# Will this change to a Trainium2 kernel pass its check?

The kernel runs 3 model parts in a row (gemma1b, dsv2, olmo1) on the 8 cores of one Trainium2 chip. It is written with Tile and Bass and kept as a source tree under src/, which a build step joins into one file. The check builds it, runs it in the instruction-level simulator with the race detector on, and compares the outputs with a reference. The source before the change passes.

## The change

~~~diff
--- a/src/common/ffn.py
+++ b/src/common/ffn.py
@@ -98,6 +98,12 @@
         for _ in range(count):
             last = env.nc.tensor.matmul(bank[:, :512], env.c.ident[:, :], weights[:, 0, :512], start=True, stop=True)
         s.pe.up(last)
+def lower_waiting(nc, s, outs, depth, down, hidden, place, columns):
+    for n in outs:
+        bank, at = place(n)
+        for k in range(depth):
+            last = nc.tensor.matmul(bank[:, at : at + columns], down(n, k), hidden(k), start=k == 0, stop=k == depth - 1)
+    return s.pe.up(last)
 def in_halves(split, first, second):
     return lambda n: first[:, :, n, :] if n < split else second[:, :, n - split, :]
 def fold(nc, pe, ident, into, parts):
--- a/src/dsv2/attn_out.py
+++ b/src/dsv2/attn_out.py
@@ -8,8 +8,8 @@
     t = z - a
     parts, n = ((m.sums0, m.sums1), SPLIT) if second else ((m.sumsx,), TILES)
     xg, sq, out = (m.xgb, m.sqb, m.h2b) if second else (m.xga, m.sqa, m.h2a)
-    banks = (b[7], b[5]) if second else (b[7],)
-    uses = [*parts, m.x1, sq, xg, m.rs, out, m.y0a, c.ident, c.ones, c.gain, c.eps, b[6], *banks] + [m.hall2a, m.ha] * second
+    banks, sums = ((b[7], b[5]), b[6]) if second else ((b[0],), b[1])
+    uses = [*parts, m.x1, sq, xg, m.rs, out, m.y0a, c.ident, c.ones, c.gain, c.eps, sums, *banks] + [m.hall2a, m.ha] * second
     with lanes.section("dsv2.attn_out", uses) as s:
         pe, act, dve = s.pe, s.act, s.dve
         s.warm()
@@ -32,8 +32,8 @@
         for k in range(TILES):
             if k % n == 0:
                 nc.tensor.wait_ge(act.sem, squared[k // n])
-            last = nc.tensor.matmul(b[6][:, :t], c.ones[:, :], sq[:, k, :], start=k == 0, stop=k == TILES - 1)
-        root = norms.root(nc, s, m.rs[:, a:z], b[6][:, :t], c.eps[:, 2:3], (pe, pe.up(last)))
+            last = nc.tensor.matmul(sums[:, :t], c.ones[:, :], sq[:, k, :], start=k == 0, stop=k == TILES - 1)
+        root = norms.root(nc, s, m.rs[:, a:z], sums[:, :t], c.eps[:, 2:3], (pe, pe.up(last)))
         if second:
             s.free(dve, ffn_pack(nc, s, m), m.ha)
         nc.vector.wait_ge(act.sem, root)
--- a/src/dsv2/latent.py
+++ b/src/dsv2/latent.py
@@ -19,8 +19,8 @@
         high = dve.up(nc.vector.tensor_copy(m.lat[:, HIGH], b[7][:, :OWN]))
         nc.vector.wait_ge(dve.sem, high)
         sums = dve.up(nc.vector.tensor_tensor(m.lat[:, LOW], b[7][:, :OWN], m.lat[:, HIGH], ALU.subtract))
+        beside[1](s)
         first = norms.root(nc, s, m.rs[:], b[7][:, :OWN], c.eps[:, 4:5], (dve, sums), scale=1.0 / 2048)
-        beside[1](s)
         nc.vector.wait_ge(act.sem, first)
         nc.vector.wait_ge(pe.sem, raw)
         dve.up(nc.vector.tensor_tensor(m.lat[:, ROTARY], b[5][:, :OWN], m.rs[:], ALU.mult))
--- a/src/dsv2/scores.py
+++ b/src/dsv2/scores.py
@@ -1,8 +1,8 @@
 from src.common import softmax
 from src.common.arena import half
-def run(env, m):
+def run(env, m, beside):
     nc, lanes, c, b = env.nc, env.lanes, env.c, env.banks
-    with lanes.section("dsv2.scores", [m.q, m.rsq, m.kn, m.kr, m.sm, m.p, m.pt, m.st, m.v, c.mask2, c.ident, *b[:6]]) as s:
+    with lanes.section("dsv2.scores", [m.q, m.rsq, m.kn, m.kr, m.sm, m.p, m.pt, m.st, m.v, c.mask2, c.ident, *b[:6], *beside[0]]) as s:
         pe, act, dve = s.pe, s.act, s.dve
         groups, turned = [], []
         for i in range(4):
@@ -10,6 +10,7 @@
             nc.tensor.matmul(b[i][:, :256], m.q[:, h, q], m.kn[:, h, :], start=True, stop=False)
             full = pe.up(nc.tensor.matmul(b[i][:, :256], m.q[:, 2, q], m.kr[:, h, :], start=False, stop=True))
             groups.append((b[i][:, :256], c.mask2[:, i % 2, :], m.sm[:, i, :], m.p[:, i, :], m.st[:, 4 * i : 4 * i + 4], full))
+        beside[1](s)
         counts = softmax.exps(nc, s, groups, lambda i: m.rsq[:, i % 2 : i % 2 + 1])
         def mix(h):
             nc.tensor.wait_ge(dve.sem, turned[h])
--- a/src/gemma1b/ffn.py
+++ b/src/gemma1b/ffn.py
@@ -6,6 +6,7 @@
 ROWS = [rows for _, rows in HIDDEN_TILES]
 MORE = 8 * (OWN - FIRST)
 WAIT = {0: (0, 1), 1: (2, 3), 2: (4, 5), 4: (6,)}
+LOWER_WAIT = (6, 7)
 def _weights(m):
     gate = lambda i, k: m.gate[:, k, AT[i] : AT[i] + ROWS[i]]
     return gate, lambda i, k: m.up0[:, k, AT[i] : AT[i] + ROWS[i]] if k < LATE else m.up1[:, k - LATE, AT[i] : AT[i] + ROWS[i]]
@@ -14,10 +15,11 @@
         nc, s, banks, tiles, TILES, *_weights(m), moving,
         ACT.Gelu_apprx_tanh, lambda i: m.act[:, i, :], lambda i: hid[: ROWS[i], i, :], columns,
     )
+def _down(m):
+    return lambda n, k: m.down0[: ROWS[k], k, 128 * n : 128 * n + 128] if n < SPLIT else m.down1[: ROWS[k], k, 128 * (n - SPLIT) : 128 * (n - SPLIT) + 128]
 def _lower(nc, s, m, banks, outs, hid, out, ready, columns, halves=None, between=None):
-    down = lambda n, k: m.down0[: ROWS[k], k, 128 * n : 128 * n + 128] if n < SPLIT else m.down1[: ROWS[k], k, 128 * (n - SPLIT) : 128 * (n - SPLIT) + 128]
     ffn.lower(
-        nc, s, banks, outs, len(ROWS), down,
+        nc, s, banks, outs, len(ROWS), _down(m),
         lambda k: hid[: ROWS[k], k, :], ready,
         out, columns, lambda bank: bank.rearrange("p (c t) -> p c t", c=8), halves, between,
     )
@@ -39,8 +41,18 @@
     groups = [(env.banks[b], tiles, ROWS[tiles[-1]]) for b, tiles in WAIT.items()]
     with env.lanes.section("gemma.leave", [m.act, m.hidb, *(bank for bank, _, _ in groups)]) as s:
         ffn.leave_waiting(env.nc, s, groups, MORE, ACT.Gelu_apprx_tanh, m.act, lambda tiles: m.hidb[:, tiles[0] : tiles[-1] + 1, :])
-def lower_piece(env, m, first, last):
-    nc, lanes, b = env.nc, env.lanes, env.banks
-    with lanes.section("gemma.lower", [m.hidb, (m.down0, m.down1)[first // SPLIT], (m.down0, m.down1)[(last - 1) // SPLIT], m.partb, *b[3 : 3 + min(3, last - first)]]) as s:
-        _lower(nc, s, m, b[3:6], range(first, last), m.hidb, lambda n: m.partb[:, :, n, :], (), MORE)
+def lower_waiting(env, m):
+    banks = [env.banks[i] for i in LOWER_WAIT]
+    work = lambda s: ffn.lower_waiting(env.nc, s, range(len(banks) * 4), len(ROWS), _down(m), lambda k: m.hidb[: ROWS[k], k, :], lambda n: (banks[n // 4], MORE * (n % 4)), MORE)
+    return (m.hidb, m.down0, m.down1, *banks), work
+def leave_lower(env, m):
+    nc, banks = env.nc, [env.banks[i] for i in LOWER_WAIT]
+    first = 4 * len(banks)
+    with env.lanes.section("gemma.leave", [m.hidb, m.down1, m.partb, *banks, env.banks[3]]) as s:
+        wide = lambda bank, n: bank[:, : MORE * n].rearrange("p (n c t) -> p c n t", n=n, c=8)
+        s.act.up(nc.scalar.copy(m.partb[:, :, 0:4, :], wide(banks[0], 4)))
+        s.dve.up(nc.vector.tensor_copy(m.partb[:, :, 4:8, :], wide(banks[1], 4)))
+        last = ffn.lower_waiting(nc, s, range(first, TILES), len(ROWS), _down(m), lambda k: m.hidb[: ROWS[k], k, :], lambda n: (env.banks[3], MORE * (n - first)), MORE)
+        nc.scalar.wait_ge(s.pe.sem, last)
+        s.act.up(nc.scalar.copy(m.partb[:, :, first:, :], wide(env.banks[3], TILES - first)))
 
--- a/src/schedule.py
+++ b/src/schedule.py
@@ -139,7 +139,7 @@
         d_keys.rotary(env, d)
         d_keys.run(env, d)
     env.nc.gpsimd.tensor_copy(env.c.y0t[:, :, :OWN], d.y0a[:])
-    d_scores.run(env, d)
+    d_scores.run(env, d, g_ffn.lower_waiting(env, g))
 def dsv2_out(env, d, g, o):
     stream = env.stream
     with Round(env.tc, [d.sumsx[:], d.sums0[:], d.sums1[:], d.hall2a[:], d.hall2b[:], g.sumsb[:]]) as r:
@@ -149,14 +149,13 @@
         r.scatter(1, d.part0[:])
         d_mix.products(env, d, 1)
         r.scatter(2, d.part1[:])
-        g_ffn.lower_piece(env, g, 0, 4)
         d_attn_out.run(env, d, False)
         r.gather(3, d.h2a[:])
-        g_ffn.lower_piece(env, g, 4, 9)
+        g_ffn.leave_lower(env, g)
         r.scatter(5, g.partb[:])
         d_attn_out.run(env, d, True)
         r.gather(4, d.h2b[:])
-        stream.sent(env.lanes, [g.pause])
+        stream.sent(env.lanes, arrived=[d.hall2b])
         env.nc.scalar.preload_act_table_set(SILU)
         d_ffn.lift(env, d)
 def dsv2_ffn(env, d, g, o):
~~~

## Review

The diff replaces gemma's lower_piece, moves the matmuls of outputs 0 to 7 into the scores section, and calls stream.sent with arrived=. This look asks where these names are defined and called in src/, and which files hold sections, streams and pauses.

~~~text
$ grep -rnE 'lower_piece|leave_waiting|lower_waiting|def sent|\.sent\(|def section|g\.pause|\.pause\b|arrived|hall2b|partb' src
src/gemma1b/plan.py:58:    "partb": (A, [128, 8, 9, 16], BF16),
src/gemma1b/ffn.py:38:def leave_waiting(env, m):
src/gemma1b/ffn.py:41:        ffn.leave_waiting(env.nc, s, groups, MORE, ACT.Gelu_apprx_tanh, m.act, lambda tiles: m.hidb[:, tiles[0] : tiles[-1] + 1, :])
src/gemma1b/ffn.py:42:def lower_piece(env, m, first, last):
src/gemma1b/ffn.py:44:    with lanes.section("gemma.lower", [m.hidb, (m.down0, m.down1)[first // SPLIT], (m.down0, m.down1)[(last - 1) // SPLIT], m.partb, *b[3 : 3 + min(3, last - first)]]) as s:
src/gemma1b/ffn.py:45:        _lower(nc, s, m, b[3:6], range(first, last), m.hidb, lambda n: m.partb[:, :, n, :], (), MORE)
src/schedule.py:67:        stream.sent(env.lanes)
src/schedule.py:80:        stream.sent(env.lanes, arrived=[g.ysums0, g.ysums1])
src/schedule.py:86:        stream.sent(env.lanes, arrived=[g.hall])
src/schedule.py:114:        stream.sent(env.lanes)
src/schedule.py:128:        g_ffn.leave_waiting(env, g)
src/schedule.py:134:        stream.sent(env.lanes)
src/schedule.py:145:    with Round(env.tc, [d.sumsx[:], d.sums0[:], d.sums1[:], d.hall2a[:], d.hall2b[:], g.sumsb[:]]) as r:
src/schedule.py:152:        g_ffn.lower_piece(env, g, 0, 4)
src/schedule.py:155:        g_ffn.lower_piece(env, g, 4, 9)
src/schedule.py:156:        r.scatter(5, g.partb[:])
src/schedule.py:159:        stream.sent(env.lanes, [g.pause])
src/schedule.py:184:        env.stream.sent(env.lanes)
src/schedule.py:196:        env.stream.sent(env.lanes)
src/schedule.py:203:        d_ffn.lower_piece(env, d, 0, 4)
src/schedule.py:205:        d_ffn.lower_piece(env, d, 4, 9)
src/schedule.py:206:        r.scatter(3, d.partb0[:])
src/schedule.py:207:        d_ffn.lower_piece(env, d, 9, 14, o_scores.products(env, o, each=4))
src/schedule.py:209:        d_ffn.lower_piece(env, d, 14, 16)
src/schedule.py:210:        r.scatter(4, d.partb1[:])
src/schedule.py:226:               d.hidb, d.partb0, d.partb1, o.k0, o.k1, o.k2, o.k3, o.v, o.wq, o.wk, o.wv, *env.banks[:6])
src/common/stream.py:7:    def sent(self, lanes, pause=(), arrived=()):
src/common/stream.py:9:        if arrived:
src/common/stream.py:10:            pool.keepalive_nop([pool.lower_ap(t[:]) for t in arrived])
src/common/order.py:105:    def section(self, name, uses):
src/common/ffn.py:41:def leave_waiting(nc, s, groups, columns, act_fn, act, hidden):
src/dsv2/plan.py:52:    "hall2b": (A + 4864, [128, 8, 16, 26], BF16),
src/dsv2/plan.py:61:    "partb0": (A + 37920, [128, 8, 8, 26], BF16),
src/dsv2/plan.py:62:    "partb1": (A + 41248, [128, 8, 8, 26], BF16),
src/dsv2/ffn.py:61:        with env.lanes.section("dsv2.pack_more", [m.hall2b, out]) as s:
src/dsv2/ffn.py:63:            s.dve.up(env.nc.vector.tensor_copy(out[:].rearrange("p n (c t) -> p c n t", c=8), m.hall2b[:, :, tiles, :]))
src/dsv2/ffn.py:70:def lower_piece(env, m, first, last, beside=((), lambda s: None)):
src/dsv2/ffn.py:72:    parts, downs = (m.partb0, m.partb1), (m.down0, m.down1)
~~~

The grep gave the calls of gemma's lower_piece in src/schedule.py lines 152 and 155, and the definitions of section in src/common/order.py line 105 and of sent in src/common/stream.py line 7. This look at src/common/order.py asks how a section guards its tiles and banks, and what the free method and semaphore counts do.

~~~text
$ cat -n src/common/order.py | sed -n '55,134p'
55	        self.marks.append({**self.known, self: self.n})
56	        return self.n
57	class Section:
58	    def __init__(self, tc, engines, name, sems, uses):
59	        self.tc, self.engines, self.name, self.uses, self.done = tc, engines, name, list(uses), {}
60	        self.lines = {e: Line(self, sems[e]) for e in ENGINES}
61	        self.early = set()
62	    def __enter__(self):
63	        self.pe, self.act, self.dve, self.pool = self.lines.values()
64	        self.ctx = self.tc.tile_critical(name=self.name, done=self.done)
65	        self.ctx.__enter__()
66	        self.engines.section = self
67	        return self
68	    def free(self, line, count, *tensors):
69	        self.done.setdefault((line.sem, count), []).extend(t[:] for t in tensors)
70	        self.early |= {id(t) for t in tensors}
71	    def warm(self):
72	        self.pool.up(self.tc.nc.gpsimd.nop())
73	    def tick(self, line):
74	        engine = getattr(self.engines, next(ENGINES[e] for e in ENGINES if self.lines[e] is line))
75	        engine.wait_ge(line.sem, line.n)
76	        line.up(engine.nop())
77	    def _users(self, name):
78	        users = [(line, line.last[name]) for line in self.lines.values() if name in line.last]
79	        users = users or [(line, line.n) for line in self.lines.values() if line.n]
80	        for line, n in users:
81	            if all(line.marks[n].get(other, 0) >= m for other, m in users):
82	                return [(line, n)]
83	        return users
84	    def __exit__(self, *exc):
85	        self.engines.section = None
86	        if exc[0] is None:
87	            for name in ENGINES.values():
88	                getattr(self.engines, name).flush()
89	            named = set(self.done)
90	            for t in self.uses:
91	                for line, n in self._users(t[:].tensor.name) if id(t) not in self.early else ():
92	                    while (line.sem, n) in named and n < line.n:
93	                        n += 1
94	                    self.done.setdefault((line.sem, n), []).append(t[:])
95	            for line in self.lines.values():
96	                assert not line.open, (self.name, line.open)
97	                if line.n:
98	                    self.done.setdefault((line.sem, line.n), [])
99	        return self.ctx.__exit__(*exc)
100	class Lanes:
101	    RING = 4
102	    def __init__(self, tc, engines):
103	        self.tc, self.engines, self.turn = tc, engines, 0
104	        self.sets = [{e: tc.alloc_semaphore(f"lane_{e}{i}") for e in ENGINES} for i in range(self.RING)]
105	    def section(self, name, uses):
106	        sems = self.sets[self.turn % self.RING]
107	        self.turn += 1
108	        return Section(self.tc, self.engines, name, sems, uses)
~~~

The same grep pointed to src/schedule.py lines 114 to 159. This look asks in which order the sections, sends, pauses and rounds stand around the moved matmuls.

~~~text
$ cat -n src/schedule.py | sed -n '90,169p'
90	def gemma_ffn(env, g, d, pid):
91	    stream = env.stream
92	    stream.gate()
93	    down0, down1 = g_layer.lower_loads(env, g)
94	    more = d_layer.attention_loads(env, d, pid)
95	    stream.run((down0, down1, more["w_kv"], [more["w_lift"]], [more["w_q"]], more["w_o"]))
96	    d_ffn.prepare(env, d.gate0, d.gate1, d.up0)
97	    d_keys.prepare(env, d)
98	    d_layer.scale_lift(env, d)
99	    tensors, keys, queries = d_layer.folds(env, d)
100	    def late(s, i):
101	        if i < 5:
102	            keys(s, range(2 * i, min(2 * i + 2, GEMMA_TILES)))
103	        else:
104	            queries(s, [i - 5])
105	        if i == 4:
106	            env.nc.scalar.preload_act_table_set(LOG_EXP)
107	    g_ffn.first(env, g, tensors, late)
108	def dsv2_attention(env, d, g, o):
109	    nc, tc, stream = env.nc, env.tc, env.stream
110	    lifts = d_layer.lift_loads(env, d)
111	    with Round(tc, [g.sumsa0[:], g.sumsa1[:], d.yall[:], d.latall[:]]) as r:
112	        r.scatter(0, g.parta0[:])
113	        r.scatter(1, g.parta1[:])
114	        stream.sent(env.lanes)
115	        stream.gate()
116	        stream.batch(lifts[0])
117	        d_layer.fold_more(env, d, range(*FOLDED))
118	        g_ffn.lift_waiting(env, g, 0, 1, 2)
119	        g_fold.start(env, g, 0)
120	        g_fold.start(env, g, 1)
121	        g_fold.finish(env, g, False, d.y0a)
122	        g_ffn.lift_waiting(env, g, 3)
123	        r.gather(2, d.y0a[:])
124	        tensors, _, queries = d_layer.folds(env, d)
125	        d_latent.own(env, d, (tensors, lambda s: queries(s, range(FOLDED[1], GEMMA_TILES))))
126	        g_ffn.lift_waiting(env, g, 4, 5, 6)
127	        nc.scalar.preload_act_table_set(GELU)
128	        g_ffn.leave_waiting(env, g)
129	        d_ffn.prepare(env, d.up1)
130	        d_ffn.prepare_lower(env, d)
131	        nc.scalar.preload_act_table_set(LOG_EXP)
132	        d_latent.tile(env, d)
133	        r.gather(3, d.lat[:], "R p f -> S p R f")
134	        stream.sent(env.lanes)
135	        stream.gate()
136	        stream.run([load] for load in lifts[1:4])
137	        d_queries.products(env, d)
138	        d_queries.turn(env, d)
139	        d_keys.rotary(env, d)
140	        d_keys.run(env, d)
141	    env.nc.gpsimd.tensor_copy(env.c.y0t[:, :, :OWN], d.y0a[:])
142	    d_scores.run(env, d)
143	def dsv2_out(env, d, g, o):
144	    stream = env.stream
145	    with Round(env.tc, [d.sumsx[:], d.sums0[:], d.sums1[:], d.hall2a[:], d.hall2b[:], g.sumsb[:]]) as r:
146	        d_mix.start(env, d)
147	        r.scatter(0, d.partx[:])
148	        d_mix.products(env, d, 0)
149	        r.scatter(1, d.part0[:])
150	        d_mix.products(env, d, 1)
151	        r.scatter(2, d.part1[:])
152	        g_ffn.lower_piece(env, g, 0, 4)
153	        d_attn_out.run(env, d, False)
154	        r.gather(3, d.h2a[:])
155	        g_ffn.lower_piece(env, g, 4, 9)
156	        r.scatter(5, g.partb[:])
157	        d_attn_out.run(env, d, True)
158	        r.gather(4, d.h2b[:])
159	        stream.sent(env.lanes, [g.pause])
160	        env.nc.scalar.preload_act_table_set(SILU)
161	        d_ffn.lift(env, d)
162	def dsv2_ffn(env, d, g, o):
163	    stream = env.stream
164	    stream.gate()
165	    stream.run(d_layer.lower_loads(env, d))
166	    more = o_layer.loads(env, o)
167	    stream.run((more["k"][:2], more["k"][2:]))
168	    env.nc.scalar.preload_act_table_set(LOG_EXP)
169	    g_fold.start(env, g)
~~~

The first grep gave sent at src/common/stream.py line 7, where an arrived list leads to a keepalive_nop. This look asks what the pause argument did that the arrived argument does not do, and on which engine each stands.

~~~text
$ cat -n src/common/stream.py | sed -n '1,60p'
1	class Stream:
2	    DEPTH = 8
3	    def __init__(self, tc):
4	        self.tc, self.turn = tc, 0
5	        self.sems = [tc.alloc_semaphore(f"stream{i}") for i in range(self.DEPTH)]
6	        self.left, self.ticks, self.need = tc.alloc_semaphore("left"), 0, 0
7	    def sent(self, lanes, pause=(), arrived=()):
8	        pool = self.tc.nc.gpsimd
9	        if arrived:
10	            pool.keepalive_nop([pool.lower_ap(t[:]) for t in arrived])
11	        with lanes.section("sent", list(pause[:1])) as s:
12	            s.pool.up(self.tc.nc.gpsimd.nop())
13	            for t in pause:
14	                self.tc.nc.gpsimd.wait_ge(s.pool.sem, s.pool.n)
15	                s.pool.up(self.tc.nc.gpsimd.memset(t[:], 0.0))
16	            self.tc.nc.gpsimd.nop().then_inc(self.left, 1)
17	        self.ticks += 1
18	    def gate(self):
19	        self.need = self.ticks
20	    def batch(self, *loads, queue=None):
21	        queue = queue or self.tc.nc.sync
22	        sem = self.sems[self.turn % self.DEPTH]
23	        loads = list(loads)
24	        tensors = list({id(load[0]): load[0] for load in loads}.values())
25	        with self.tc.tile_critical(name=f"load{self.turn}", done={(sem, 16 * len(loads)): [t[:] for t in tensors]}):
26	            if self.need:
27	                queue.wait_ge(self.left, self.need)
28	                self.need = 0
29	            for tensor, source, *dst in loads:
30	                queue.dma_start(dst[0] if dst else tensor[:], source).then_inc(sem, 16)
31	        self.turn += 1
32	    def run(self, batches):
33	        for loads in batches:
34	            self.batch(*loads)
35	def pieces(tensor, source, cuts, dst=None):
36	    dst = tensor[:] if dst is None else dst
37	    edges = [0, *cuts, source.shape[1]]
38	    return [(tensor, source[:, a:z, :], dst[:, a:z, :]) for a, z in zip(edges, edges[1:])]
~~~

src/common/stream.py lines 7 to 16 showed that the pause tiles get a memset on gpsimd, while arrived tiles get a keepalive_nop ahead of the section. Banks 6 and 7 must now hold results from the scores section until gemma.leave. This look asks which banks src/dsv2/mix.py, whose calls stand between, writes.

~~~text
$ cat -n src/dsv2/mix.py | sed -n '1,45p'
1	from src.common import ffn
2	from src.dsv2.config import FIRST, OWN, SPLIT
3	def start(env, m):
4	    nc, c, b = env.nc, env.c, env.banks
5	    uses = [m.mixa, m.mixb, m.wo, m.partx, b[0], b[1], b[2], b[3]]
6	    with env.lanes.section("dsv2.mix", uses) as s:
7	        pe, act, dve = s.pe, s.act, s.dve
8	        s.warm()
9	        wide = lambda ap: ap.rearrange("p (c t) -> p c t", c=8)
10	        ready = []
11	        for out, tokens in ((m.mixa, slice(0, FIRST)), (m.mixb, slice(FIRST, OWN))):
12	            for h in range(2):
13	                ready.append(dve.up(nc.vector.tensor_copy(wide(out[:, h, :]), wide(b[h][:, :256])[:, :, tokens])))
14	        nc.tensor.wait_ge(dve.sem, ready[1])
15	        for i in range(2):
16	            bank = b[2 + i]
17	            for j in range(8):
18	                for k in range(2):
19	                    at = 128 * (8 * i + j)
20	                    last = nc.tensor.matmul(bank[:, 48 * j : 48 * j + 48], m.wo[:, k, at : at + 128], m.mixa[:, k, :], start=k == 0, stop=k == 1)
21	            full = pe.up(last)
22	            dst, got = m.partx[:, :, 8 * i : 8 * i + 8, :], bank[:, :384].rearrange("p (n c t) -> p c n t", n=8, c=8)
23	            if i:
24	                nc.vector.wait_ge(pe.sem, full)
25	                s.free(dve, dve.up(nc.vector.tensor_copy(dst, got)), m.partx)
26	            else:
27	                nc.scalar.wait_ge(pe.sem, full)
28	                s.free(act, act.up(nc.scalar.copy(dst, got)), m.partx)
29	        s.free(dve, ready[3], m.mixa, m.mixb)
30	        s.tick(act)
31	        s.tick(dve)
32	def products(env, m, half):
33	    b = env.banks
34	    part, banks = (m.part0, m.part1)[half], ([b[4], b[5], b[0], b[1]], b[2:6])[half]
35	    with env.lanes.section("dsv2.products", [m.mixb, m.wo, part, *banks]) as s:
36	        s.warm()
37	        ffn.lower(
38	            env.nc, s, banks, range(SPLIT * half, SPLIT * half + SPLIT), 2,
39	            lambda n, k: m.wo[:, k, 128 * n : 128 * n + 128],
40	            lambda k: m.mixb[:, k, :], (),
41	            lambda n: part[:, :, n - SPLIT * half, :], 8 * (OWN - FIRST), lambda bank: bank.rearrange("p (c t) -> p c t", c=8), sent=part,
42	        )
~~~

The callers are known from src/schedule.py lines 108 to 161. This look asks where the memory offsets in src/gemma1b/plan.py stand, those of down0, down1 and pause among them.

~~~text
$ grep -rnE . src/gemma1b/plan.py
1:from src.common.arena import BF16, CONST, F32, WEIGHT as W, WORK as A
2:TABLE = {
3:    "wk0": (W, [128, 4, 256], BF16),
4:    "wk1": (W + 2048, [128, 5, 256], BF16),
5:    "wv": (W + 4608, [128, 9, 256], BF16),
6:    "wq": (W + 9216, [128, 9, 256], BF16),
7:    "wo": (W + 13824, [128, 2, 1152], BF16),
8:    "gate": (W + 22080, [128, 9, 864], BF16),
9:    "up0": (W + 37632, [128, 4, 864], BF16),
10:    "up1": (W + 44544, [128, 5, 864], BF16),
11:    "down0": (W + 53184, [128, 7, 640], BF16),
12:    "down1": (W + 62144, [128, 7, 512], BF16),
13:    "xo": (A, [128, 1152], BF16),
14:    "xt": (A + 2304, [128, 9, 48], F32),
15:    "sq": (A + 4032, [128, 9, 48], BF16),
16:    "xg": (A + 4896, [128, 9, 48], F32),
17:    "rs": (A + 49600, [128, 48], F32),
18:    "kprod": (A + 6624, [128, 4, 48], F32),
19:    "ksq": (A + 7392, [128, 2, 48], BF16),
20:    "krs": (A + 7584, [128, 48], F32),
21:    "kvo": (A + 7776, [128, 4, 48], BF16),
22:    "kvall": (A + 8160, [128, 8, 4, 48], BF16),
23:    "xgo": (A + 11232, [128, 9, 48], BF16),
24:    "xq": (W + 69312, [128, 2, 1152], BF16),
25:    "sqq": (W + 73920, [128, 9, 192], BF16),
26:    "xgq": (A + 20544, [128, 9, 192], BF16),
27:    "vt": (A + 47008, [128, 2, 384], BF16),
28:    "v": (A + 43168, [128, 3, 256], BF16),
29:    "qprod": (A + 15168, [128, 4, 192], F32),
30:    "qsq": (A + 18240, [128, 2, 192], BF16),
31:    "rq": (A + 19008, [128, 2], F32),
32:    "rs2": (A + 19072, [128, 48], F32),
33:    "pause": (W + 79744, [128, 1024], BF16),
34:    "qt": (A + 19776, [128, 2, 192], BF16),
35:    "sm": (A + 20544, [128, 2, 384], F32),
36:    "p": (A + 23616, [128, 2, 384], BF16),
37:    "qraw": (A + 25920, [128, 2, 192], F32),
38:    "kraw": (A + 27456, [128, 2, 48], F32),
39:    "pt": (A + 28224, [128, 3, 192], BF16),
40:    "st": (A + 29376, [128, 16], F32),
(65 lines in all)
~~~

The first grep pointed to src/dsv2/plan.py lines 52 to 62 for hall2b and its base. This look asks which bytes the dsv2 tiles occupy.

~~~text
$ cat -n src/dsv2/plan.py | sed -n '1,80p'
1	from src.common.arena import BF16, CONST, F32, WEIGHT as W, WORK as A
2	TABLE = {
3	    "wk": (W + 69312, [128, 16, 192], BF16),
4	    "wq": (W + 87744, [128, 16, 384], BF16),
5	    "wqr": (W + 100032, [128, 9, 128], BF16),
6	    "lift": (W + 104128, [128, 4, 512], BF16),
7	    "wo": (W + 108224, [128, 2, 2048], BF16),
8	    "gate0": (W + 116480, [128, 5568], BF16),
9	    "gate1": (W + 127616, [128, 5568], BF16),
10	    "up0": (W, [128, 5568], BF16),
11	    "up1": (W + 11136, [128, 5568], BF16),
12	    "down0": (W + 22272, [128, 6, 1024], BF16),
13	    "down1": (W + 34560, [128, 6, 1024], BF16),
14	    "wtmp": (A + 39712, [128, 2, 384], F32),
15	    "sel": (A + 39712, [128, 128], F32),
16	    "y0a": (CONST + 5536, [128, 9, 32], BF16),
17	    "yall": (W + 138752, [128, 8, 9, 32], BF16),
18	    "rsq": (A + 53952, [128, 2], F32),
19	    "xga": (A + 13280, [128, 16, 6], F32),
20	    "xgb": (A + 13664, [128, 16, 26], F32),
21	    "sq": (A + 15328, [128, 9, 32], BF16),
22	    "sqa": (A + 15328, [128, 16, 6], BF16),
23	    "sqb": (A + 15520, [128, 16, 26], BF16),
24	    "rs": (A + 15904, [128, 32], F32),
25	    "lat": (A + 17440, [128, 224], BF16),
26	    "latall": (A + 28896, [128, 8, 224], BF16),
27	    "lsq": (A + 13280, [128, 4, 256], BF16),
28	    "lrs": (A + 17888, [128, 256], F32),
29	    "rsl": (A + 53984, [128, 2], F32),
30	    "mixa": (A + 18720, [128, 2, 48], BF16),
31	    "mixb": (A + 18912, [128, 2, 208], BF16),
32	    "q": (A + 32480, [128, 3, 256], BF16),
33	    "kn": (A + 34016, [128, 2, 256], BF16),
34	    "kr": (A + 16352, [128, 2, 256], BF16),
35	    "v": (A + 36064, [128, 2, 256], BF16),
36	    "t": (A + 47008, [128, 2, 256], F32),
37	    "kt": (A + 20736, [128, 2, 256], F32),
38	    "sm": (W + 146944, [128, 4, 256], F32),
39	    "st": (A + 53888, [128, 16], F32),
40	    "p": (W + 138752, [128, 4, 256], BF16),
41	    "pt": (W + 144896, [128, 2, 2, 256], BF16),
42	    "partx": (A + 37088, [128, 8, 16, 6], BF16),
43	    "part0": (A + 38624, [128, 8, 8, 26], BF16),
44	    "part1": (A + 41952, [128, 8, 8, 26], BF16),
45	    "sumsx": (A + 22848, [128, 8, 16, 6], BF16),
46	    "sums0": (A + 24384, [128, 8, 8, 26], BF16),
47	    "sums1": (A + 27712, [128, 8, 8, 26], BF16),
48	    "x1": (A + 32480, [128, 16, 32], F32),
49	    "h2a": (A + 16352, [128, 16, 6], BF16),
50	    "h2b": (A + 16544, [128, 16, 26], BF16),
51	    "hall2a": (A + 3328, [128, 8, 16, 6], BF16),
52	    "hall2b": (A + 4864, [128, 8, 16, 26], BF16),
53	    "ha": (A + 17504, [128, 16, 48], BF16),
54	    "hb0": (A + 37088, [128, 8, 208], BF16),
55	    "hb1": (A + 40416, [128, 8, 208], BF16),
56	    "act": (A + 34560, [128, 3, 208], F32),
57	    "hida": (A + 19744, [128, 6, 48], BF16),
58	    "hidb": (A, [128, 6, 208], BF16),
59	    "parta": (A + 23232, [128, 8, 16, 6], BF16),
60	    "sumsa": (A + 24768, [128, 8, 16, 6], BF16),
61	    "partb0": (A + 37920, [128, 8, 8, 26], BF16),
62	    "partb1": (A + 41248, [128, 8, 8, 26], BF16),
63	    "sumsb0": (A + 44576, [128, 8, 8, 26], BF16),
64	    "sumsb1": (A + 47904, [128, 8, 8, 26], BF16),
65	    "y1t": (A + 51232, [128, 16, 32], BF16),
66	    "nat0": (A + 23232, [128, 1024], BF16),
67	    "nat1": (A + 20736, [128, 1024], BF16),
68	}
~~~

src/dsv2/mix.py showed banks 0 to 5 only, and partb starts at A. Banks 6 and 7 now cross src/dsv2/mix.py and attn_out, and lanes have a ring of four semaphore sets. This look asks where lib/concourse names tile_critical together with semaphores or done.

~~~text
$ grep -rnE 'def tile_critical|critical.*(sem|clear|done)|done.*(sem|critical)|(clear|reset|reuse).*critical' lib/concourse
(library or docs, not printed)
~~~

src/dsv2/plan.py showed lat at A plus 17440 and rs at A plus 15904. The latent hunk in the diff moves beside ahead of norms.root. This look asks how src/dsv2/latent.py waits on pe and which banks and tiles root reads.

~~~text
$ cat -n src/dsv2/latent.py | sed -n '1,60p'
1	from src.common import norms
2	from src.common.consts import ALU
3	from src.dsv2.config import GEMMA_TILES as G, OWN, TILES
4	SHARE = 512 * 1e-6 / 2048
5	LATENT, ROTARY, HIGH, LOW = slice(0, 128), *(slice(128 + OWN * i, 128 + OWN * (i + 1)) for i in range(3))
6	def own(env, m, beside):
7	    nc, lanes, c, b = env.nc, env.lanes, env.c, env.banks
8	    uses = [m.y0a, m.sq, m.rs, m.lat, c.ones, c.eps, b[5], b[7], *beside[0]]
9	    with lanes.section("dsv2.own", uses) as s:
10	        pe, act, dve = s.pe, s.act, s.dve
11	        squared = act.up(norms.squares(nc, m.sq[:], m.y0a[:]))
12	        for at in (0, 64):
13	            for k in range(G):
14	                last = nc.tensor.matmul(b[5][at : at + 64, :OWN], m.wk[:, k, 128:], m.y0a[:, k, :], start=k == 0, stop=k == G - 1)
15	        raw = pe.up(last)
16	        nc.tensor.wait_ge(act.sem, squared)
17	        total = pe.up(norms.total(nc, c.ones, b[7][:, :OWN], lambda k: m.sq[:, k % G, :], TILES))
18	        nc.vector.wait_ge(pe.sem, total)
19	        high = dve.up(nc.vector.tensor_copy(m.lat[:, HIGH], b[7][:, :OWN]))
20	        nc.vector.wait_ge(dve.sem, high)
21	        sums = dve.up(nc.vector.tensor_tensor(m.lat[:, LOW], b[7][:, :OWN], m.lat[:, HIGH], ALU.subtract))
22	        first = norms.root(nc, s, m.rs[:], b[7][:, :OWN], c.eps[:, 4:5], (dve, sums), scale=1.0 / 2048)
23	        beside[1](s)
24	        nc.vector.wait_ge(act.sem, first)
25	        nc.vector.wait_ge(pe.sem, raw)
26	        dve.up(nc.vector.tensor_tensor(m.lat[:, ROTARY], b[5][:, :OWN], m.rs[:], ALU.mult))
27	def tile(env, m):
28	    nc, c, bank = env.nc, env.c, env.banks[6]
29	    with env.lanes.section("dsv2.latent", [m.yall, m.wk, m.lat, m.sel, c.pos, bank]) as s:
30	        s.warm()
31	        for k in range(G):
32	            last = nc.tensor.matmul(bank[:, :256], m.wk[:, k, :128], m.yall[:, :, k, :], start=k == 0, stop=k == G - 1)
33	        nc.vector.wait_ge(s.pe.sem, s.pe.up(last))
34	        first = s.dve.up(nc.vector.tensor_scalar(m.sel[:], bank[:, :128], c.pos[:, 6:7], None, ALU.mult))
35	        nc.vector.wait_ge(s.dve.sem, first)
36	        s.free(s.dve, s.dve.up(nc.vector.scalar_tensor_tensor(m.lat[:, LATENT], bank[:, 128:256], c.pos[:, 7:8], m.sel[:], ALU.mult, ALU.add)), m.lat)
37	        s.tick(s.dve)
~~~

src/schedule.py line 140 calls d_keys.run; the end of the Round opened at line 111 and a gpsimd copy at line 141 stand between it and the scores section, which now also takes banks 6 and 7. This look asks which banks and sections src/dsv2/keys.py uses there.

~~~text
$ cat -n src/dsv2/keys.py | sed -n '1,60p'
1	from src.common import norms
2	from src.common.consts import ACT, ALU
3	from src.dsv2.config import LATENT_TILES as L, OWN
4	from src.dsv2.latent import HIGH, LATENT, LOW, ROTARY, SHARE
5	def rotary(env, m):
6	    nc, c, b = env.nc, env.c, env.banks
7	    with env.lanes.section("dsv2.rotary", [m.latall, m.kr, m.kt, c.turn32, c.cos2, c.sin2, b[1]]) as s:
8	        pe, dve, pool = s.pe, s.dve, s.pool
9	        wide, order = (lambda ap: ap.rearrange("p (c j) -> p c j", c=8)), (lambda ap: ap.rearrange("p (j c) -> p c j", c=8))
10	        raw = m.latall[:, :, ROTARY]
11	        swapped = pe.up(nc.tensor.matmul(b[1][:, :256], c.turn32[:, :], raw, start=True, stop=True))
12	        with_cos = pool.up(nc.gpsimd.tensor_tensor(wide(m.kt[:, 0, :]), raw, order(c.cos2[:]), ALU.mult))
13	        nc.vector.wait_ge(pe.sem, swapped)
14	        t = dve.up(nc.vector.tensor_tensor(wide(m.kt[:, 1, :]), wide(b[1][:, :256]), order(c.sin2[:]), ALU.mult))
15	        nc.vector.wait_ge(dve.sem, t)
16	        nc.vector.wait_ge(pool.sem, with_cos)
17	        for h in range(2):
18	            rows = slice(64 * h, 64 * h + 64)
19	            dve.up(nc.vector.tensor_tensor(m.kr[rows, h, :], m.kt[rows, 0, :], m.kt[rows, 1, :], ALU.add))
20	def prepare(env, m):
21	    env.nc.gpsimd.memset(m.kr[:], 0.0)
22	def run(env, m):
23	    nc, c, b = env.nc, env.c, env.banks
24	    made, sums, columns, values = (b[2], b[4]), b[3], b[0], (b[5], b[6])
25	    uses = [m.latall, m.lsq, m.lrs, m.rsl, m.rsq, m.lift, m.kn, m.v, c.ones, c.eps, *made, sums, columns, *values, b[7]]
26	    with env.lanes.section("dsv2.keys", uses) as s:
27	        pe, act, dve = s.pe, s.act, s.dve
28	        slots = lambda first, last: m.latall[:, first:last, LATENT]
29	        into = m.lsq[:].rearrange("p n (i t) -> p (n i) t", i=2)
30	        squared = act.up(norms.squares(nc, into, slots(0, 8)))
31	        for r in range(8):
32	            rows = slice(OWN * (r % 4), OWN * (r % 4) + OWN)
33	            for term in (HIGH, LOW):
34	                last = nc.tensor.matmul(b[7][rows, r // 4 : r // 4 + 1], m.latall[0:1, r, term], c.ones[0:1, 0:1], start=term is HIGH, stop=term is LOW)
35	        turned = pe.up(last)
36	        fulls = []
37	        for h in range(2):
38	            for n in range(L):
39	                last = nc.tensor.matmul(made[h][:, :256], m.lift[:, n, 256 * h : 256 * h + 128], slots(2 * n, 2 * n + 2), start=n == 0, stop=n == L - 1)
40	            fulls.append(pe.up(last))
41	        nc.tensor.wait_ge(act.sem, squared)
42	        total = pe.up(norms.total(nc, c.ones, sums[:, :256], lambda n: m.lsq[:, n, :], L))
43	        for i in range(2):
44	            for n in range(L):
45	                last = nc.tensor.matmul(columns[:, i : i + 1], m.lsq[:, n, 128 * i : 128 * i + 128], c.ones[:, 0:1], start=n == 0, stop=n == L - 1)
46	        flipped = pe.up(last)
47	        ready = []
48	        for i in range(2):
49	            for n in range(L):
50	                w = m.lift[:, n, :].rearrange("p (h e) -> p h e", h=2)[:, :, 128:256]
51	                last = nc.tensor.matmul(values[i][:, :256], m.latall[:, 2 * n + i, LATENT], w, start=n == 0, stop=n == L - 1)
52	            ready.append(pe.up(last))
53	        wide = lambda ap: ap.rearrange("p (c j) -> p c j", c=8)
54	        nc.vector.wait_ge(pe.sem, turned)
55	        share = dve.up(nc.vector.tensor_scalar(m.rsl[:], b[7][:, 0:2], SHARE, None, ALU.mult))
56	        nc.vector.wait_ge(pe.sem, total)
57	        both = dve.up(nc.vector.scalar_tensor_tensor(wide(m.lrs[:]), m.latall[:, :, HIGH], SHARE, wide(sums[:, :256]), ALU.mult, ALU.add))
58	        root = norms.root(nc, s, m.lrs[:], m.lrs[:], c.eps[:, 3:4], (dve, both))
59	        nc.vector.wait_ge(pe.sem, flipped)
60	        nc.vector.wait_ge(dve.sem, share)
~~~

src/dsv2/keys.py lines 24 to 25 list banks 6 and 7, and src/dsv2/latent.py line 22 reads bank 7 in root. This look asks who else in dsv2 writes or reads banks.

~~~text
$ grep -rnE 'banks|\bb\[|bank\b.*=' src/dsv2
src/dsv2/latent.py:7:    nc, lanes, c, b = env.nc, env.lanes, env.c, env.banks
src/dsv2/latent.py:8:    uses = [m.y0a, m.sq, m.rs, m.lat, c.ones, c.eps, b[5], b[7], *beside[0]]
src/dsv2/latent.py:14:                last = nc.tensor.matmul(b[5][at : at + 64, :OWN], m.wk[:, k, 128:], m.y0a[:, k, :], start=k == 0, stop=k == G - 1)
src/dsv2/latent.py:17:        total = pe.up(norms.total(nc, c.ones, b[7][:, :OWN], lambda k: m.sq[:, k % G, :], TILES))
src/dsv2/latent.py:19:        high = dve.up(nc.vector.tensor_copy(m.lat[:, HIGH], b[7][:, :OWN]))
src/dsv2/latent.py:21:        sums = dve.up(nc.vector.tensor_tensor(m.lat[:, LOW], b[7][:, :OWN], m.lat[:, HIGH], ALU.subtract))
src/dsv2/latent.py:22:        first = norms.root(nc, s, m.rs[:], b[7][:, :OWN], c.eps[:, 4:5], (dve, sums), scale=1.0 / 2048)
src/dsv2/latent.py:26:        dve.up(nc.vector.tensor_tensor(m.lat[:, ROTARY], b[5][:, :OWN], m.rs[:], ALU.mult))
src/dsv2/latent.py:28:    nc, c, bank = env.nc, env.c, env.banks[6]
src/dsv2/latent.py:32:            last = nc.tensor.matmul(bank[:, :256], m.wk[:, k, :128], m.yall[:, :, k, :], start=k == 0, stop=k == G - 1)
src/dsv2/mix.py:4:    nc, c, b = env.nc, env.c, env.banks
src/dsv2/mix.py:5:    uses = [m.mixa, m.mixb, m.wo, m.partx, b[0], b[1], b[2], b[3]]
src/dsv2/mix.py:13:                ready.append(dve.up(nc.vector.tensor_copy(wide(out[:, h, :]), wide(b[h][:, :256])[:, :, tokens])))
src/dsv2/mix.py:16:            bank = b[2 + i]
src/dsv2/mix.py:20:                    last = nc.tensor.matmul(bank[:, 48 * j : 48 * j + 48], m.wo[:, k, at : at + 128], m.mixa[:, k, :], start=k == 0, stop=k == 1)
src/dsv2/mix.py:22:            dst, got = m.partx[:, :, 8 * i : 8 * i + 8, :], bank[:, :384].rearrange("p (n c t) -> p c n t", n=8, c=8)
src/dsv2/mix.py:33:    b = env.banks
src/dsv2/mix.py:34:    part, banks = (m.part0, m.part1)[half], ([b[4], b[5], b[0], b[1]], b[2:6])[half]
src/dsv2/mix.py:35:    with env.lanes.section("dsv2.products", [m.mixb, m.wo, part, *banks]) as s:
src/dsv2/mix.py:38:            env.nc, s, banks, range(SPLIT * half, SPLIT * half + SPLIT), 2,
src/dsv2/mix.py:41:            lambda n: part[:, :, n - SPLIT * half, :], 8 * (OWN - FIRST), lambda bank: bank.rearrange("p (c t) -> p c t", c=8), sent=part,
src/dsv2/queries.py:6:    nc, b = env.nc, env.banks
src/dsv2/queries.py:7:    with env.lanes.section("dsv2.queries", [m.yall, m.wq, m.wqr, *(b[i] for i in BANK.values())]) as s:
src/dsv2/queries.py:11:                last = nc.tensor.matmul(b[BANK[n]][:, :256], w, m.yall[:, :, k, :], start=k == 0, stop=k == G - 1)
src/dsv2/queries.py:14:    nc, c, b = env.nc, env.c, env.banks
src/dsv2/queries.py:15:    uses = [m.q, m.t, c.turn32, c.cos2, c.sin2, b[0], *(b[i] for i in BANK.values())]
src/dsv2/queries.py:19:        got = act.up(nc.scalar.activation(m.q[:, 2, :], b[BANK[2]][:, :256], ACT.Copy, scale=SCALE))
src/dsv2/queries.py:21:        swapped = pe.up(nc.tensor.matmul(b[0][:, :256], c.turn32[:, :], m.q[:, 2, :], start=True, stop=True))
src/dsv2/queries.py:25:        t = dve.up(nc.vector.tensor_tensor(wide(m.t[:, 1, :]), wide(b[0][:, :256]), order(c.sin2[:]), ALU.mult))
src/dsv2/queries.py:27:            act.up(nc.scalar.activation(m.q[:, n, :], b[BANK[n]][:, :256], ACT.Copy, scale=SCALE))
src/dsv2/output.py:6:    c, banks, nat = env.c, env.banks[2:4], (m.nat0, m.nat1)[half]
src/dsv2/output.py:7:    with env.lanes.section("dsv2.rows", [m.y1t, c.ident, nat, *banks]) as s:
src/dsv2/output.py:8:        leave.rows(env.nc, s, banks, c.ident, lambda k: m.y1t[:, SPLIT * half + k, :], OWN, SPLIT, nat, each=SPLIT // 2)
src/dsv2/fold.py:9:        y = bank[:, : n * t].rearrange("p (n t) -> p n t", n=n)
src/dsv2/fold.py:13:    _run(env, m, "dsv2.fold", m.sumsa, slice(0, TILES), 0, FIRST, env.banks[5])
src/dsv2/fold.py:16:    _run(env, m, "dsv2.fold", (m.sumsb0, m.sumsb1)[half], tiles, FIRST, OWN, env.banks[half])
src/dsv2/ffn.py:11:def _lift(nc, s, m, banks, tiles, hid, moving, columns, split):
src/dsv2/ffn.py:13:        nc, s, banks, tiles, TILES,
src/dsv2/ffn.py:18:def _lower(nc, s, m, banks, outs, hid, out, ready, columns, beside=None, halves=None, sent=()):
src/dsv2/ffn.py:20:        nc, s, banks, outs, 6,
(84 lines in all)
~~~

The first grep pointed to src/common/order.py line 105, and lines 77 to 98 of that file use line.last, line.marks and line.open. This look asks how an instruction on a bank is tied to a later count.

~~~text
$ cat -n src/common/order.py | sed -n '1,56p'
1	ENGINES = {"pe": "tensor", "act": "scalar", "dve": "vector", "pool": "gpsimd"}
2	class Engine:
3	    def __init__(self, engines, line, engine):
4	        self.engines, self.line, self.engine, self.waits = engines, line, engine, []
5	    def wait_ge(self, sem, count):
6	        if self.engines.section:
7	            self.waits.append((sem, count))
8	            self.engines.section.lines[self.line].learn(sem, count)
9	        else:
10	            self.engine.wait_ge(sem, count)
11	    def flush(self):
12	        for sem, count in self.waits:
13	            self.engine.wait_ge(sem, count)
14	        self.waits = []
15	    def __getattr__(self, name):
16	        op = getattr(self.engine, name)
17	        section = self.engines.section
18	        if not section or not callable(op):
19	            return op
20	        def call(*args, **kwargs):
21	            first, self.waits = self.waits[:1], self.waits[1:]
22	            self.flush()
23	            ins = op(*args, **kwargs)
24	            for sem, count in first:
25	                ins.wait_op(sem, count, "sem-ge")
26	            section.lines[self.line].touch(ins, [*args, *kwargs.values()])
27	            return ins
28	        return call if name not in ("lower_ap", "preload_act_table_set") else op
29	class Engines:
30	    def __init__(self, nc):
31	        self.nc, self.section = nc, None
32	        for line, name in ENGINES.items():
33	            setattr(self, name, Engine(self, line, getattr(nc, name)))
34	    def __getattr__(self, name):
35	        return getattr(self.nc, name)
36	class Line:
37	    def __init__(self, section, sem):
38	        self.section, self.sem, self.n = section, sem, 0
39	        self.order, self.open, self.last = {}, [], {}
40	        self.known, self.marks = {}, [{}]
41	    def learn(self, sem, count):
42	        for line in self.section.lines.values():
43	            if line.sem is sem:
44	                seen = {**(line.marks[count] if count <= line.n else {}), line: count}
45	                self.known |= {other: max(n, self.known.get(other, 0)) for other, n in seen.items()}
46	    def touch(self, ins, operands):
47	        self.order[ins.ins.name] = at = len(self.order)
48	        self.open += [(at, x.tensor.name) for x in operands if hasattr(x, "tensor")]
49	    def up(self, ins):
50	        ins.then_inc(self.sem, 1)
51	        self.n += 1
52	        at = self.order.get(ins.ins.name, -1)
53	        self.last |= {name: self.n for i, name in self.open if i <= at}
54	        self.open = [(i, name) for i, name in self.open if i > at]
55	        self.marks.append({**self.known, self: self.n})
56	        return self.n
~~~

The bank grep stopped at 40 of 84 lines before attn_out, so its unchanged lines remain unread. src/common/order.py lines 49 to 56 tie each touched bank to the next count. The latent beside body, the softmax helper, the internals of tile_critical and the Round class are also unread. The question for the check is whether banks 6 and 7 keep their contents and whether the changed send order completes.

## Verdict

1. Gemma lower matmuls move into dsv2.scores, into banks 6 and 7; leave_lower copies them out and computes output 8 in bank 3. The first attn_out moves to banks 0 and 1.
2. Lost bank contents: between the two sections stand mix.start (banks 0 to 3, src/dsv2/mix.py:5), products (banks 4, 5, 0, 1 and then 2 to 5, line 34) and the first attn_out (0 and 1 in the diff). Its unchanged body was not read, so this is open but likely closed.
3. Missing dependency: keys uses banks 6 and 7 (src/dsv2/keys.py:24-25). Scores and gemma.leave list them, and src/common/order.py:49-56 and 77-98 put in done the last counts of the engines that used them, or one such count where its marks cover the others. Part of partb is copied by act and part by dve; neither learns the other, so both counts are kept.
4. Reused semaphore sets: the ring has four sets (src/common/order.py:101-106), and scores and the first attn_out share one. The library's treatment was not read; open, likely sound.
5. Latent: root waits for the dve count sums, returned before beside. Moving it behind beside keeps that wait, and line 24 still waits for first. The body of beside is unread.
6. Send: keepalive_nop on hall2b replaces the pause memset ahead of the left increment (src/common/stream.py:9-16). A block on gpsimd weighs most. The gather is issued first at src/schedule.py:158. Likely no cycle.
7. The change likely passes.

Forecast: passes.

## The check

~~~text
tile_stack_gemma1b_dsv2_olmo1.py: 48 modules, 2064 lines
Relative error of output 0 in the simulator: 5.159e-03
Relative error of output 1 in the simulator: 6.825e-03
Relative error of output 2 in the simulator: 7.693e-03
1 passed
~~~

## What the pass rests on

The check passed, so banks 6 and 7 kept their contents through dsv2.attn_out, whose unchanged lines stayed unread. This look asks whether all of its PSUM uses go through the names banks and sums, and how many columns it would write over.

~~~text
$ cat -n src/dsv2/attn_out.py | sed -n '1,60p'
1	from src.common import ffn, norms
2	from src.common.consts import ALU, gain
3	from src.dsv2.config import FIRST, GEMMA_TILES as G, OWN, SPLIT, TILES
4	from src.dsv2.ffn import pack as ffn_pack
5	def run(env, m, second):
6	    nc, lanes, c, b = env.nc, env.lanes, env.c, env.banks
7	    a, z = (FIRST, OWN) if second else (0, FIRST)
8	    t = z - a
9	    parts, n = ((m.sums0, m.sums1), SPLIT) if second else ((m.sumsx,), TILES)
10	    xg, sq, out = (m.xgb, m.sqb, m.h2b) if second else (m.xga, m.sqa, m.h2a)
11	    banks, sums = ((b[7], b[5]), b[6]) if second else ((b[0],), b[1])
12	    uses = [*parts, m.x1, sq, xg, m.rs, out, m.y0a, c.ident, c.ones, c.gain, c.eps, sums, *banks] + [m.hall2a, m.ha] * second
13	    with lanes.section("dsv2.attn_out", uses) as s:
14	        pe, act, dve = s.pe, s.act, s.dve
15	        s.warm()
16	        fulls = [ffn.fold(nc, pe, c.ident, bank[:, : n * t], lambda r: sums[:, r, :, :]) for bank, sums in zip(banks, parts)]
17	        squared = []
18	        for i, (full, bank) in enumerate(zip(fulls, banks)):
19	            y = bank[:, : n * t].rearrange("p (n t) -> p n t", n=n)
20	            nc.vector.wait_ge(pe.sem, full)
21	            for first, last, res in ((0, G, 0), (G, TILES, G)):
22	                first, last = max(first, n * i), min(last, n * i + n)
23	                if first < last:
24	                    residual = m.y0a[:, first - res : last - res, a:z]
25	                    x1 = dve.up(nc.vector.tensor_tensor(m.x1[:, first:last, a:z], residual, y[:, first - n * i : last - n * i, :], ALU.add))
26	            tiles = slice(n * i, n * i + n)
27	            nc.scalar.wait_ge(dve.sem, x1)
28	            squared.append(act.up(norms.squares(nc, sq[:, tiles, :], m.x1[:, tiles, a:z])))
29	            nc.vector.wait_ge(dve.sem, x1)
30	            gains = norms.over_tokens(gain(c, "dsv2_g_m")[:, tiles], t)
31	            scaled = dve.up(nc.vector.tensor_tensor(xg[:, tiles, :], m.x1[:, tiles, a:z], gains, ALU.mult))
32	        for k in range(TILES):
33	            if k % n == 0:
34	                nc.tensor.wait_ge(act.sem, squared[k // n])
35	            last = nc.tensor.matmul(sums[:, :t], c.ones[:, :], sq[:, k, :], start=k == 0, stop=k == TILES - 1)
36	        root = norms.root(nc, s, m.rs[:, a:z], sums[:, :t], c.eps[:, 2:3], (pe, pe.up(last)))
37	        if second:
38	            s.free(dve, ffn_pack(nc, s, m), m.ha)
39	        nc.vector.wait_ge(act.sem, root)
40	        nc.vector.wait_ge(dve.sem, scaled)
41	        s.free(dve, dve.up(nc.vector.tensor_tensor(out[:], xg[:], norms.over_tiles(m.rs[:, a:z], TILES), ALU.mult)), out)
42	        s.tick(dve)
~~~

src/dsv2/attn_out.py lines 11 to 41 answered the question: its PSUM writes go through banks and sums, with n * t columns for the fold and t for the sums. The question for the run is what happens when the first half returns to banks 7 and 6 while these hold the waiting gemma products.

The bank choice at src/dsv2/attn_out.py line 11 keeps the first dsv2.attn_out out of banks 6 and 7, which hold eight gemma output tiles from dsv2.scores until leave_lower copies them into partb. With the old choice, the fold writes bank 7 and the sum of squares writes bank 6 between these two sections. Sections list the banks, so the accesses stay ordered, and each bank is the same tensor, so neither the race detector nor the read check likely objects. partb should then carry fold results and sums in those columns, and wrong numbers should reach the outputs.

~~~diff
--- a/src/dsv2/attn_out.py
+++ b/src/dsv2/attn_out.py
@@ -8,7 +8,7 @@
     t = z - a
     parts, n = ((m.sums0, m.sums1), SPLIT) if second else ((m.sumsx,), TILES)
     xg, sq, out = (m.xgb, m.sqb, m.h2b) if second else (m.xga, m.sqa, m.h2a)
-    banks, sums = ((b[7], b[5]), b[6]) if second else ((b[0],), b[1])
+    banks, sums = ((b[7], b[5]), b[6]) if second else ((b[7],), b[6])
     uses = [*parts, m.x1, sq, xg, m.rs, out, m.y0a, c.ident, c.ones, c.gain, c.eps, sums, *banks] + [m.hall2a, m.ha] * second
     with lanes.section("dsv2.attn_out", uses) as s:
         pe, act, dve = s.pe, s.act, s.dve
~~~

Wrong values: the kernel should build and run to the end without a race or read error, and the comparison should fail with a relative error above the tolerance in at least one output.

~~~text
tile_stack_gemma1b_dsv2_olmo1.py: 48 modules, 2064 lines
Relative error of output 0 in the simulator: 3.645e-01
Relative error of output 1 in the simulator: 6.825e-03
Relative error of output 2 in the simulator: 7.693e-03
E   AssertionError: relative error 3.645467e-01 > 2e-2 in output 0
E   assert 0.36454666934494473 < 0.02
1 failed
~~~

## Why

In the changed kernel, dsv2.scores leaves eight gemma output tiles in banks 6 and 7 until leave_lower in src/gemma1b/ffn.py copies them into partb. Between these two sections, src/dsv2/mix.py uses banks 0 to 5, and line 11 of src/dsv2/attn_out.py gives the first dsv2.attn_out banks 0 and 1. With that choice the check passed. With banks 7 and 6 restored there, output 0 failed at 3.645e-01, while outputs 1 and 2 kept their errors. That run moved both banks together, so the fold's write and the sums' write are not separated; no run isolates the latent move or the keepalive_nop on hall2b. In these runs, output 0 held where the first dsv2.attn_out wrote no bank with gemma products awaiting their copy, and failed where it did.

Read before the verdict: src/common/order.py:55-134, src/schedule.py:90-169, src/common/stream.py:1-60, src/dsv2/mix.py:1-45, src/dsv2/plan.py:1-80, src/dsv2/latent.py:1-60, src/dsv2/keys.py:1-60, src/common/order.py:1-56.
